# Will this change to a Trainium2 kernel pass its check?

The kernel runs 3 model parts in a row (f5, fnetb, gmlpl) on the 8 cores of one Trainium2 chip. It is written with Tile and Bass and kept as a source tree under src/, which a build step joins into one file. The check builds it, runs it in the instruction-level simulator with the race detector on, and compares the outputs with a reference. The source before the change passes.

## The change

~~~diff
--- a/src/common/norms.py
+++ b/src/common/norms.py
@@ -18,17 +18,15 @@
         rstd(self.env, self.mv[:, 1:2], self.mv[:, 1:2], self.eps)
     def center(self, out, src):
         self.nc.vector.tensor_scalar(out, src, self.mv[:, 0:1], self.mv[:, 1:2], ALU.subtract, ALU.mult)
-    def apply(self, outs, src, gain, bias, tmp):
+    def apply(self, out, src, gain, bias, tmp, rows=None):
         self.nc.vector.scalar_tensor_tensor(tmp, src, self.mv[:, 0:1], gain, ALU.subtract, ALU.mult)
-        for lo, out in outs:
-            hi = lo + out.shape[0]
-            self.nc.vector.scalar_tensor_tensor(out, tmp[lo:hi], self.mv[lo:hi, 1:2], bias[lo:hi], ALU.mult, ALU.add)
+        self.nc.vector.scalar_tensor_tensor(out, tmp, self.mv[:, 1:2], bias, ALU.mult, ALU.add)
+        n, width = 128 // self.G, out.shape[1]
+        for g in range(self.G if rows is not None else 0):
+            self.nc.vector.tensor_copy(rows[:, width * g:width * g + width], out[n * g:n * g + n, :])
 def rstd(env, out, var, eps):
     env.nc.vector.tensor_scalar(out, var, eps, None, ALU.add)
     env.nc.gpsimd.tensor_tensor(out, out, env.consts.minus_half[:, 0:out.shape[1]], ALU.pow)
-def rows_of(tile, groups, width):
-    n = 128 // groups
-    return [(n * g, tile[:, width * g:width * g + width]) for g in range(groups)]
 def plan(tag, groups, first, last):
     return [(f"{tag}_st", 32, first, last), (f"{tag}_ap", 24 * groups, first, last), (f"{tag}_mv", 32, first, last)]
 
--- a/src/common/warm.py
+++ b/src/common/warm.py
@@ -2,6 +2,6 @@
 def warm(env, n, bank=BANK, size=512):
     if n:
         ps, zeros = env.ps("warm", bank), env.consts.zeros
-        for _ in range((3 * n + 1) // 2):
+        for _ in range(n):
             env.nc.tensor.matmul(ps[:, 0:size], zeros[:, 0:128], zeros[:, 0:size], start=True, stop=True)
 
--- a/src/f5/qkv.py
+++ b/src/f5/qkv.py
@@ -23,12 +23,12 @@
     nc, k = env.nc, env.consts
     ps = env.ps("c_ps", 0)
     for i in range(9):
-        left, right = (k.ones[0:1, 0:1], b[0:1, :]) if i == 0 else (m0[:, i - 1:i], w[:, i - 1, :])
-        nc.tensor.matmul(ps[0:1, 0:384], left, right, start=i == 0, stop=i == 8)
-    row = env.sb("c_row", [1, 256], F32)
-    nc.scalar.copy(row[:], ps[0:1, 0:256])
-    row_v = env.sb("c_v", [1, 128])
-    nc.scalar.copy(row_v[:], ps[0:1, 256:384])
+        for g in range(3):
+            left, right = (k.ones[0:1, 0:1], b[0:1]) if i == 0 else (m0[:, i - 1:i], w[:, i - 1])
+            nc.tensor.matmul(ps[32 * g:32 * g + 1, 0:128], left, right[:, 128 * g:128 * g + 128], start=i == 0, stop=i == 8)
+    row, row_v = env.fp("c_row", [1, 256]), env.sb("c_v", [1, 128])
+    for g, out in enumerate((row[:, 0:128], row[:, 128:256], row_v[:])):
+        nc.scalar.copy(out, ps[32 * g:32 * g + 1, 0:128])
     ps = env.ps("c_ps2", 1)
     for i in range(2):
         nc.tensor.matmul(ps[:, i:i + 1], row[0:1, 128 * i:128 * i + 128], k.ones_f[0:1, 0:1], start=True, stop=True)
--- a/src/fnetb/config.py
+++ b/src/fnetb/config.py
@@ -21,7 +21,7 @@
     ("x_next", 1536, "fn0_ffn", "fn1_mix"),
 ]
 for _s, _m, _end in ((0, "fn0_mix", "f5_early"), (1, "fn1_mix", "gm_mix")):
-    PLAN += [(f"uT{_s}", 1536, _m, _m), (f"fn_tmp{_s}", 1536, _m, _m), (f"m_rows{_s}", 1536, _m, _end)] + norms.plan(f"ln_a{_s}", G, _m, _m)
+    PLAN += [(f"uT{_s}", 1536, _m, _m), (f"fn_tmp{_s}", 1536, _m, _m), (f"m_rows{_s}", 1536, _m, _end), (f"m_out{_s}", 768, _m, _m)] + norms.plan(f"ln_a{_s}", G, _m, _m)
     PLAN += [(f"{_k}_a{_s}", 768, "f5_out", _m) for _k in "gb"] + [(f"{_k}_b{_s}", 384, "f5_out", _end) for _k in "gb"]
     for _g in (1, 0):
         _a, _b = (("fn0_ffn", "f5_early"), ("fn1_ffn", "gm_mix" if _g == 0 else "fn1_ffn"))[_s]
@@ -31,7 +31,7 @@
                  (f"{_t}_hidT", 1536, _a, _b), (f"{_t}_part", 3072, _a, _b), (f"{_t}_tmp", 768, _a, _b)]
         PLAN += norms.plan(f"ln_b{_s}{_g}", 4, _a, _b)
 for _g in range(2):
-    PLAN += [(f"x1_all{_g}", 3072, "start", "fn1_mix"), (f"y1_g{_g}", 384, "fn1_ffn", "end"), (f"y1_rows{_g}", 1536, "fn1_ffn", "end"), (f"y1_all{_g}", 3072, "fn1_mix", "end")]
+    PLAN += [(f"x1_all{_g}", 3072, "start", "fn1_mix"), (f"fn0{_g}_out", 384, "fn0_ffn", "f5_early"), (f"fn1{_g}_out", 384, "fn1_ffn", "end"), (f"y1_rows{_g}", 1536, "fn1_ffn", "end"), (f"y1_all{_g}", 3072, "fn1_mix", "end")]
 for _w in WEIGHTS:
     PLAN += _w.plan()
 
--- a/src/fnetb/ffn.py
+++ b/src/fnetb/ffn.py
@@ -16,15 +16,12 @@
     norm = norms.Norm(env, f"ln_b{sub}{g}", 4, C.EPS, banks[1], keep_warm)
     norm.measure(ps[:, 0:W])
     norm.root()
-    affine, tmp = w[f"aff{sub}"], env.fp(f"{tag}_tmp", [128, W])
-    args = ps[:, 0:W], affine["gb"][:], affine["bb"][:], tmp[:]
+    affine, tmp, out = w[f"aff{sub}"], env.fp(f"{tag}_tmp", [128, W]), env.sb(f"{tag}_out", [128, W])
+    rows = env.x_next[32 * g:32 * g + 32, :] if sub == 0 else None
+    norm.apply(out[:], ps[:, 0:W], affine["gb"][:], affine["bb"][:], tmp[:], rows)
     if sub == 0:
-        rows = env.x_next[32 * g:32 * g + 32, :]
-        norm.apply(norms.rows_of(rows, 4, W), *args)
         yield ex.gather_rows(f"x1_all{g}", rows)
     else:
-        out = env.sb(f"y1_g{g}", [128, W])
-        norm.apply([(0, out[:])], *args)
         yield out
         result = env.sb(f"y1_rows{g}", [32, C.D])
         for c in range(4):
--- a/src/fnetb/mixing.py
+++ b/src/fnetb/mixing.py
@@ -34,7 +34,7 @@
     for stage in stages:
         env.enter(stage)
     norm.root()
-    x1, aff = env.sb(f"m_rows{sub}", [64, C.D]), w[f"aff{sub}"]
-    norm.apply(norms.rows_of(x1, 2, C.W), ps[:, 0:C.W], aff["ga"][:], aff["ba"][:], env.fp(f"fn_tmp{sub}", [128, C.W])[:])
+    x1, out, aff = env.sb(f"m_rows{sub}", [64, C.D]), env.sb(f"m_out{sub}", [128, C.W]), w[f"aff{sub}"]
+    norm.apply(out[:], ps[:, 0:C.W], aff["ga"][:], aff["ba"][:], env.fp(f"fn_tmp{sub}", [128, C.W])[:], x1)
     return x1
 
--- a/src/gmlpl/config.py
+++ b/src/gmlpl/config.py
@@ -13,7 +13,7 @@
 PLAN = [
     ("wpos", 1024, "f5_out", "gm_mix"), ("wposT", 1024, "fn1_mix", "gm_mix"), ("bpos", 512, "f5_out", "gm_mix"),
     ("g_in", 512, "f5_out", "gm_in"), ("b_in", 512, "f5_out", "gm_in"), ("g_s", 768, "f5_out", "gm_mix"),
-    ("b_s", 768, "f5_out", "gm_mix"), ("in_tmp", 1024, "fn1_ffn", "gm_in"), ("h_rows", 2048, "fn1_ffn", "gm_in"),
+    ("b_s", 768, "f5_out", "gm_mix"), ("in_tmp", 1024, "fn1_ffn", "gm_in"), ("h_out", 512, "fn1_ffn", "gm_in"), ("h_rows", 2048, "fn1_ffn", "gm_in"),
     ("h_all", 4096, "fn1_mix", "gm_in"), ("gm_xT", 4096, "gm_in", "gm_in"), ("side", 1536, "gm_in", "gm_mix"),
     ("side_st", 64, "gm_in", "gm_mix"), ("side_row", 512, "gm_in", "gm_mix"), ("side_got", 512, "fn1_mix", "gm_mix"),
     ("side_ev", 384, "gm_in", "gm_mix"), ("side_mv", 32, "gm_in", "gm_mix"), ("side_rs", 32, "gm_in", "gm_mix"), ("side_tmp", 1536, "gm_mix", "gm_mix"),
--- a/src/gmlpl/enter.py
+++ b/src/gmlpl/enter.py
@@ -17,6 +17,6 @@
     norm.measure(ps[:, 0:256])
     norm.root()
     h = env.sb("h_rows", [32, C.D])
-    norm.apply(norms.rows_of(h, 4, 256), ps[:, 0:256], g_in[:], b_in[:], env.fp("in_tmp", [128, 256])[:])
+    norm.apply(env.sb("h_out", [128, 256])[:], ps[:, 0:256], g_in[:], b_in[:], env.fp("in_tmp", [128, 256])[:], h)
     return ex.gather_rows("h_all", h[:])
 
~~~

## Review

The diff adds planned tiles (m_out, fn0_out, h_out), drops y1_g, and changes the warm count, the c_ps matmuls and Norm.apply. Starting from the word PLAN in the diff: which files consume these plan entries, and where are env.sb, env.fp and env.ps defined?

~~~text
$ grep -rnE 'PLAN|def (sb|fp|ps|enter|plan)\b|y1_g|c_row|c_v\b|c_ps' src
src/gmlpl/config.py:13:PLAN = [
src/gmlpl/config.py:25:    PLAN += _w.plan()
src/schedule.py:15:    plan = consts.PLAN + f5_config.PLAN + fnetb_config.PLAN + gmlpl_config.PLAN
src/common/stream.py:51:    def plan(self):
src/common/consts.py:6:PLAN = [
src/common/env.py:10:    def enter(self, stage):
src/common/env.py:14:    def sb(self, name, shape, dtype=BF):
src/common/env.py:16:    def fp(self, name, shape):
src/common/env.py:18:    def ps(self, name, bank, shape=(128, 512), dtype=F32):
src/common/ffn.py:81:def plan(tag, width, hidden, first, last):
src/common/norms.py:32:def plan(tag, groups, first, last):
src/fnetb/config.py:19:PLAN = [
src/fnetb/config.py:24:    PLAN += [(f"uT{_s}", 1536, _m, _m), (f"fn_tmp{_s}", 1536, _m, _m), (f"m_rows{_s}", 1536, _m, _end)] + norms.plan(f"ln_a{_s}", G, _m, _m)
src/fnetb/config.py:25:    PLAN += [(f"{_k}_a{_s}", 768, "f5_out", _m) for _k in "gb"] + [(f"{_k}_b{_s}", 384, "f5_out", _end) for _k in "gb"]
src/fnetb/config.py:30:        PLAN += [(f"m{_s}_all{_g}", 3072, _first, _b), (f"m{_s}_got{_g}", 3072, _first, _b), (f"{_t}_xT", 3072, _a, _b),
src/fnetb/config.py:32:        PLAN += norms.plan(f"ln_b{_s}{_g}", 4, _a, _b)
src/fnetb/config.py:34:    PLAN += [(f"x1_all{_g}", 3072, "start", "fn1_mix"), (f"y1_g{_g}", 384, "fn1_ffn", "end"), (f"y1_rows{_g}", 1536, "fn1_ffn", "end"), (f"y1_all{_g}", 3072, "fn1_mix", "end")]
src/fnetb/config.py:36:    PLAN += _w.plan()
src/fnetb/ffn.py:26:        out = env.sb(f"y1_g{g}", [128, W])
src/f5/config.py:29:PLAN = [
src/f5/config.py:39:    ("c_row", 1024, "f5_qkv", "f5_qkv"), ("c_col", 32, "f5_qkv", "f5_qkv"), ("c_v", 256, "f5_qkv", "f5_att"),
src/f5/config.py:53:    PLAN += [(f"gate_a_{_n}", 4 * _w, "f5_att", _b), (f"gate_f_{_n}", 4 * _w, "f5_att", _b), (f"x_{_n}", 2 * _w, "f5_front", _b),
src/f5/config.py:58:    PLAN += norms.plan(f"ln_{_n}", _g.G, "f5_out", _b) + ffn.plan(_n, _w, 2 * _w, "f5_out", _b)
src/f5/config.py:60:    PLAN += _w.plan()
src/f5/qkv.py:24:    ps = env.ps("c_ps", 0)
src/f5/qkv.py:28:    row = env.sb("c_row", [1, 256], F32)
src/f5/qkv.py:30:    row_v = env.sb("c_v", [1, 128])
src/f5/qkv.py:32:    ps = env.ps("c_ps2", 1)
~~~

The plan entries are gathered at src/schedule.py:15, and sb, fp and ps are defined in src/common/env.py:14-18. From that line 15: how does src/schedule.py order the stages and hand the gathered plan to the memory placement?

~~~text
$ cat -n src/schedule.py | sed -n '1,70p'
1	from src.common import consts
2	from src.common.arena import Arena
3	from src.common.env import Env
4	from src.common.exchange import round_of
5	from src.common.order import run as run_to_end
6	from src.common.stream import Stream
7	from src.common.warm import warm
8	from src.f5 import config as f5_config, layer as f5
9	from src.fnetb import config as fnetb_config, layer as fnetb, mixing
10	from src.gmlpl import config as gmlpl_config, layer as gmlpl, tables as gmlpl_tables
11	STAGES = ["start", "x0", "x1", "f5_mod", "f5_front", "f5_qkv", "f5_att", "f5_out", "f5_norm", "f5_ffn",
12	          "fn0_mix", "fn0_ffn", "f5_early", "fn1_mix", "fn1_ffn", "fn1_early", "gm_in", "gm_mix", "gm_out", "end"]
13	LIMIT = 212800
14	def run(tc, ins, outs):
15	    plan = consts.PLAN + f5_config.PLAN + fnetb_config.PLAN + gmlpl_config.PLAN
16	    with tc.sbuf_pool(name="sbuf", bufs=1) as sbuf, tc.psum_pool(name="psum", bufs=1) as psum:
17	        env = Env(tc, ins, outs, Arena(sbuf, psum, plan, STAGES, LIMIT))
18	        env.stream = Stream(env)
19	        biases = {**f5.BIASES, **fnetb.BIASES, **gmlpl.BIASES}
20	        rows = [("f5_mod", name, lambda env, n=name: env.stream.row(n, env.ins[biases[n]])) for name in biases]
21	        late = [("f5_out", "late consts", lambda env: env.consts.late(env))]
22	        env.loads = f5.HEAD + rows + f5.LOADS + late + fnetb.LOADS + gmlpl.LOADS
23	        with tc.manual_schedule():
24	            with round_of(env, {**f5_config.BUFFERS, **fnetb_config.FIRST_BUFFERS}) as ex:
25	                env.consts = consts.Consts(env, lambda: env.enter("start"))
26	                env.enter("x0")
27	                env.enter("x1")
28	                every, late, early = f5.run(env, ex)
29	                fillers = (lambda: (f5.store_late(env, every), warm(env, 8)), lambda: env.enter("f5_early"))
30	                x = fnetb.first(env, ex, lambda s: every[:, s, :], [every], late, fillers)
31	                early = run_to_end(early)
32	            with round_of(env, {**f5_config.REST_BUFFERS, **fnetb_config.LAST_BUFFERS, **gmlpl_config.BUFFERS}) as ex:
33	                tail(env, ex, mixing.run(env, 1, *x, ("fn1_mix",)), late, early)
34	def tail(env, ex, x1, late, early):
35	    env.enter("fn1_ffn")
36	    hot, cold = fnetb.last(env, ex, 1, x1, (0, 1, 2, 3, 4)), fnetb.last(env, ex, 0, x1, (5, 6, 0, 1, 5))
37	    next(hot)
38	    next(cold)
39	    env.w["pos"] = gmlpl_tables.token_weights(env, *env.w["gm_pos"])
40	    warm(env, 12)
41	    next(hot)
42	    next(cold)
43	    y1 = next(hot)
44	    gm = gmlpl.run(env, ex, y1)
45	    next(gm)
46	    next(cold)
47	    f5.send_rest(ex, late, early)
48	    next(gm)
49	    next(hot, None)
50	    next(gm)
51	    f5.store_rest(env, ex)
52	    next(gm)
53	    next(cold)
54	    next(cold, None)
55	    for g in (1, 0):
56	        fnetb.store_set(env, ex, g)
57	    next(gm, None)
~~~

Stages run from start to end at src/schedule.py:11-12, the plan goes into Arena with LIMIT 212800, and warm is issued at lines 29 and 40. Following Norm.apply and warm from the diff: which lines call them, rows_of or x_next, and where does Arena start?

~~~text
$ grep -rnE '\.apply\(|Norm\(|rows_of|\.center\(|x_next|warm\(|keep_warm|def (place|pack|enter|claim|tile|get|release|bank|__init__)\b|class Arena' src
src/gmlpl/enter.py:15:    warm(env, 2)
src/gmlpl/enter.py:16:    norm = norms.Norm(env, "ln_in", 4, C.EPS, 1, 4)
src/gmlpl/enter.py:20:    norm.apply(norms.rows_of(h, 4, 256), ps[:, 0:256], g_in[:], b_in[:], env.fp("in_tmp", [128, 256])[:])
src/gmlpl/spatial.py:34:    warm(env, 8)
src/schedule.py:29:                fillers = (lambda: (f5.store_late(env, every), warm(env, 8)), lambda: env.enter("f5_early"))
src/schedule.py:40:    warm(env, 12)
src/common/warm.py:2:def warm(env, n, bank=BANK, size=512):
src/common/section.py:4:    def __init__(self, env, name, tiles):
src/common/arena.py:29:class Arena:
src/common/arena.py:30:    def __init__(self, sbuf, psum, plan, stages, limit):
src/common/arena.py:34:    def tile(self, name, shape, dtype):
src/common/arena.py:41:    def bank(self, name, first, shape=(128, 512), dtype=mybir.dt.float32):
src/common/split.py:6:    def __init__(self, env, tag, n_blocks, banks):
src/common/split.py:12:    def bank(self, s):
src/common/stream.py:13:    def __init__(self, env):
src/common/stream.py:39:    def __init__(self, tile, view, ones):
src/common/stream.py:46:    def __init__(self, name, n_k, width, step, first, last):
src/common/consts.py:23:    def __init__(self, env, urgent):
src/common/env.py:5:    def __init__(self, tc, ins, outs, arena):
src/common/env.py:10:    def enter(self, stage):
src/common/ffn.py:8:    def __init__(self, env, tag, groups, width, hidden, banks):
src/common/exchange.py:4:    def __init__(self, env, cc, buffers):
src/common/norms.py:4:    def __init__(self, env, tag, groups, eps, bank, keep_warm=0):
src/common/norms.py:5:        self.env, self.nc, self.tag, self.G, self.eps, self.bank, self.keep_warm = env, env.nc, tag, groups, eps, bank, keep_warm
src/common/norms.py:14:        warm(self.env, self.keep_warm)
src/common/norms.py:29:def rows_of(tile, groups, width):
src/fnetb/mixing.py:30:    warm(env, 2)
src/fnetb/mixing.py:31:    norm = norms.Norm(env, f"ln_a{sub}", 2, C.EPS, 3, 4)
src/fnetb/mixing.py:38:    norm.apply(norms.rows_of(x1, 2, C.W), ps[:, 0:C.W], aff["ga"][:], aff["ba"][:], env.fp(f"fn_tmp{sub}", [128, C.W])[:])
src/fnetb/config.py:21:    ("x_next", 1536, "fn0_ffn", "fn1_mix"),
src/fnetb/layer.py:13:    env.x_next = env.sb("x_next", [64, C.D])
src/fnetb/layer.py:22:    return lambda s: got[s // 2][:, s % 2, :], list(got.values()), env.x_next
src/fnetb/layer.py:24:    return ffn.run(env, ex, 1, g, x1, banks, in_steps=g == 0, keep_warm=3 * g)
src/fnetb/ffn.py:4:def run(env, ex, sub, g, x1, banks, in_steps=False, keep_warm=0):
src/fnetb/ffn.py:16:    norm = norms.Norm(env, f"ln_b{sub}{g}", 4, C.EPS, banks[1], keep_warm)
src/fnetb/ffn.py:22:        rows = env.x_next[32 * g:32 * g + 32, :]
src/fnetb/ffn.py:23:        norm.apply(norms.rows_of(rows, 4, W), *args)
src/fnetb/ffn.py:27:        norm.apply([(0, out[:])], *args)
src/build.py:44:    def __init__(self, name):
src/build.py:181:    def place(name):
(52 lines in all)
~~~

Norm.apply is called at enter.py:20, mixing.py:38 and fnetb/ffn.py:23 and 27; Arena starts at src/common/arena.py:29. Following the plan from that grep: how does Arena choose offsets, and what happens above LIMIT?

~~~text
$ cat -n src/common/arena.py | sed -n '1,60p'
1	import random
2	from concourse import mybir
3	ALIGN = 32
4	BANK = 2048
5	def fit(plan, stages, order):
6	    placed, out = [], {}
7	    for i in order:
8	        name, size, first, last = plan[i]
9	        a, b = stages.index(first), stages.index(last)
10	        size, at = -(-size // ALIGN) * ALIGN, 0
11	        for lo, hi, x, y in sorted(placed):
12	            if x <= b and a <= y and lo < at + size and at < hi:
13	                at = hi
14	        placed.append((at, at + size, a, b))
15	        out[name] = at
16	    return out, max(hi for _, hi, _, _ in placed)
17	def solve(plan, stages, limit):
18	    assert len({e[0] for e in plan}) == len(plan), "two entries share a name"
19	    assert all(stages.index(a) <= stages.index(b) for _, _, a, b in plan), "an entry ends before it starts"
20	    for seed in range(200):
21	        rnd = random.Random(seed)
22	        weight = [e[1] * (1 + (0.5 * rnd.random() if seed else 0)) for e in plan]
23	        out, end = fit(plan, stages, sorted(range(len(plan)), key=lambda i: -weight[i]))
24	        if end <= limit:
25	            return out
26	    raise AssertionError(f"no fit within {limit}; bytes per stage: {peaks(plan, stages)}")
27	def peaks(plan, stages):
28	    return {s: sum(size for _, size, a, b in plan if stages.index(a) <= i <= stages.index(b)) for i, s in enumerate(stages)}
29	class Arena:
30	    def __init__(self, sbuf, psum, plan, stages, limit):
31	        self.sbuf, self.psum = sbuf, psum
32	        self.offsets = solve(plan, stages, limit)
33	        self.sizes = {name: size for name, size, _, _ in plan}
34	    def tile(self, name, shape, dtype):
35	        words = 1
36	        for n in shape[1:]:
37	            words *= n
38	        size = words * mybir.dt.size(dtype)
39	        assert size <= self.sizes[name], f"{name}: {size} bytes, {self.sizes[name]} planned"
40	        return self.sbuf.tile(shape, dtype, name=name, offset=self.offsets[name])
41	    def bank(self, name, first, shape=(128, 512), dtype=mybir.dt.float32):
42	        return self.psum.tile(list(shape), dtype, name=name, offset=first * BANK)
~~~

The function fit places entries first-fit in arena.py:5-16, sharing bytes only when stage ranges miss each other, and solve raises at line 26 if 200 seeds exceed the limit. From schedule.py:28-51, where f5 sends and stores late: which f5 tiles are still read at late points?

~~~text
$ cat -n src/f5/layer.py | sed -n '1,80p'
1	from src.common.order import run as run_to_end
2	from src.common.warm import warm
3	from src.fnetb import tables as fnetb_tables
4	from src.f5.attention import Attention
5	from src.f5 import block, config as C, front, modulation, qkv, rope
6	BIASES = {"bo": "f5_b_o", "bup": "f5_b_up", "bdown": "f5_b_down"}
7	HEAD = [
8	    ("start", "mod", modulation.load), ("start", "rope", rope.load), *C.X.entries("f5_x"),
9	    *C.WMOD.entries("f5_w_mod"), ("x1", "qkv", qkv.load), *C.WO.entries("f5_w_o"),
10	]
11	LOADS = [
12	    *C.WUP.entries("f5_w_up"), ("f5_front", "own", lambda env: {g.name: block.load_rows(env, g) for g in (C.LATE, C.EARLY)}),
13	    *C.WDOWN.entries("f5_w_down"),
14	]
15	def head(env, ex, heads):
16	    w = env.w
17	    stage, fills = front.run(env, w["x"]), qkv.fills(env, heads)
18	    next(stage)
19	    s = modulation.silu(env, w["mod"][0])
20	    next(stage)
21	    sc = modulation.silu_column(env, s)
22	    for _ in range(2):
23	        warm(env, 1)
24	        next(fills, None)
25	        next(stage)
26	    rows = modulation.compute(env, ex, sc, w["wmod"], w["mod"][1])
27	    tables = rope.tables(env, *w["rope"])
28	    for _ in range(2):
29	        next(fills, None)
30	        next(stage)
31	        warm(env, 2)
32	    run_to_end(fills)
33	    next(stage)
34	    warm(env, 2)
35	    xT = run_to_end(stage)
36	    cols, scale, landed = modulation.columns(env, rows)
37	    env.stream.hold(landed)
38	    for name in ("f5_mod", "f5_front", "f5_qkv"):
39	        env.enter(name)
40	    wm, m0 = qkv.scale_rows(env, w["qkv"][0], cols)
41	    col, row_v = qkv.constants(env, *w["qkv"], m0)
42	    qkv.Projection(env, xT, wm, col, *tables, heads[:2]).run()
43	    return Attention(env, *heads, xT, wm, row_v), rows, (scale, cols[:, 24:32], scale, cols)
44	def run(env, ex):
45	    w = env.w
46	    heads = qkv.open_heads(env)
47	    attention, rows, columns = head(env, ex, heads)
48	    env.enter("f5_att")
49	    mixed = attention.run()
50	    both = modulation.halves(env, rows)
51	    got = {name: ex.scatter(f"got_{name}", mixed[name][:]) for name in ("late", "early")}
52	    gates = {g.name: [modulation.spread(env, both, g, m, name, i) for i, (m, name) in enumerate(((2, "gate_a"), (5, "gate_f")))]
53	             for g in (C.LATE, C.EARLY)}
54	    warm(env, 4)
55	    late = block.run(env, C.LATE, got["late"], w["own"]["late"], gates["late"], columns, w, (0, 1, 2, 3, 3, 7), 5)
56	    early = block.run(env, C.EARLY, got["early"], w["own"]["early"], gates["early"], columns, w, (4, 5, 6, 6, 6, 0), 0)
57	    next(late)
58	    env.enter("f5_out")
59	    next(late)
60	    next(late)
61	    next(early)
62	    env.enter("f5_norm")
63	    next(late)
64	    env.consts.finish(env, w["late consts"])
65	    env.enter("f5_ffn")
66	    y_late = next(late)
67	    every = ex.gather_rows("y_late_all", y_late[:, 0:768], (0, 1))
68	    run_to_end(late)
69	    for _ in range(3):
70	        next(early)
71	    w["ct"] = fnetb_tables.token_tables(env, w["ct_rows"])
72	    return every, y_late, early
73	def send_rest(ex, y_late, y_early):
74	    ex.gather_rows("y_early_all", y_early[:], (0,))
75	    ex.gather_rows("y_late_end", y_late[:, 768:1024], (0, 1))
76	def store_late(env, every):
77	    block.store(env, C.LATE, every, 0, 768)
78	def store_rest(env, ex):
79	    block.store(env, C.LATE, ex["y_late_end"], 768, 256)
80	    block.store(env, C.EARLY, ex["y_early_all"], 0, 1024)
~~~

Lines 38-42 of f5/layer.py enter f5_mod, f5_front and f5_qkv, then call qkv.scale_rows, constants and Projection; the tile spans of store_late and store_rest were not shown. Following qkv.constants from line 41: which shapes, partitions and banks do its operands and neighbours use?

~~~text
$ cat -n src/f5/qkv.py | sed -n '1,75p'
1	from src.common.env import ACT, ALU, F32
2	from src.common.section import Section
3	from src.f5 import config as C
4	def load(env):
5	    w, b = env.sb("wqkv", [128, 8, 384]), env.sb("bqkv", [1, 384])
6	    env.stream.load(w, [(w[:, :, 128 * i:128 * i + 128], env.ins[f"f5_w_{name}"].rearrange("(k p) n -> p k n", p=128)) for i, name in enumerate("qkv")])
7	    env.stream.load(b, [(b[0:1, 128 * i:128 * i + 128], env.ins[f"f5_b_{name}"].rearrange("(a n) -> a n", a=1)) for i, name in enumerate("qkv")], env.nc.scalar)
8	    return w, b
9	def scale_rows(env, w, cols):
10	    nc = env.nc
11	    g1 = env.sb("mod1", [128, 8], F32)
12	    nc.vector.tensor_scalar(g1[:], cols[:, 8:16], 1.0, None, ALU.add)
13	    m0 = env.sb("mod0", [128, 8])
14	    nc.vector.tensor_copy(m0[:], cols[:, 0:8])
15	    wm = env.sb("wqkv_m", [128, 8, 384])
16	    for i in range(8):
17	        if i % 4 == 3:
18	            nc.scalar.activation(wm[:, i, :], w[:, i, :], ACT.Copy, scale=g1[:, i:i + 1])
19	        else:
20	            nc.vector.tensor_scalar(wm[:, i, :], w[:, i, :], g1[:, i:i + 1], None, ALU.mult)
21	    return wm, m0
22	def constants(env, w, b, m0):
23	    nc, k = env.nc, env.consts
24	    ps = env.ps("c_ps", 0)
25	    for i in range(9):
26	        left, right = (k.ones[0:1, 0:1], b[0:1, :]) if i == 0 else (m0[:, i - 1:i], w[:, i - 1, :])
27	        nc.tensor.matmul(ps[0:1, 0:384], left, right, start=i == 0, stop=i == 8)
28	    row = env.sb("c_row", [1, 256], F32)
29	    nc.scalar.copy(row[:], ps[0:1, 0:256])
30	    row_v = env.sb("c_v", [1, 128])
31	    nc.scalar.copy(row_v[:], ps[0:1, 256:384])
32	    ps = env.ps("c_ps2", 1)
33	    for i in range(2):
34	        nc.tensor.matmul(ps[:, i:i + 1], row[0:1, 128 * i:128 * i + 128], k.ones_f[0:1, 0:1], start=True, stop=True)
35	    col = env.sb("c_col", [128, 2], F32)
36	    nc.scalar.copy(col[:], ps[:, 0:2])
37	    return col, row_v
38	def open_heads(env):
39	    q, k = [[env.sb(f"{name}_a{h}", [128, C.T]) for h in range(2)] for name in "qk"]
40	    return q, k, env.sb("v_a", [128, 6, 2, 65])
41	def fills(env, heads):
42	    q, k, v = heads
43	    todo = [(v[:, :, :, 64:65], 1.0)]
44	    for h in range(2):
45	        todo += [(q[h][64:128, :], 0.0), (k[h][64:128, :], 0.0), (k[h][64:65, :], 1.0)]
46	    for i, (tile, value) in enumerate(todo):
47	        env.nc.gpsimd.memset(tile, value)
48	        if i % 2:
49	            yield
50	class Projection:
51	    def __init__(self, env, xT, wm, col, cosT, sinT, rope, heads):
52	        self.env, self.nc, self.xT, self.wm, self.col, self.heads = env, env.nc, xT, wm, col, heads
53	        self.cosT, self.sinT, self.rope = cosT, sinT, rope
54	        self.b = [env.sb(f"{name}_b", [128, C.T]) for name in "qk"]
55	        self.c = [env.sb(f"rope_c{u}", [128, 384]) for u in range(2)]
56	        self.s = [env.sb(f"rope_s{u}", [128, 384]) for u in range(2)]
57	        self.p_ps = [env.ps(f"qk_ps{u}", 2 + u) for u in range(2)]
58	        self.r_ps = [env.ps(f"rot_ps{u}", 4 + u) for u in range(2)]
59	        self.free_p, self.free_r = [None, None], [None, None]
60	    def project(self, s, i, u):
61	        at = slice(384 * u, 384 * u + 384)
62	        s.need("pe", self.free_p[u])
63	        for k in range(8):
64	            mm = self.nc.tensor.matmul(self.p_ps[u][:, 0:384], self.wm[:, k, 128 * i:128 * i + 128], self.xT[:, k, at], start=k == 0, stop=k == 7)
65	        s.need("act", s.mark("pe", mm))
66	        take = self.nc.scalar.activation(self.b[i][:, at], self.p_ps[u][:, 0:384], ACT.Identity, bias=self.col[:, i:i + 1])
67	        self.free_p[u] = s.mark("act", take)
68	        return self.free_p[u]
69	    def rotate(self, s, i, u, ready):
70	        at, vector = slice(384 * u, 384 * u + 384), self.nc.vector
71	        s.need("pe", ready, self.free_r[u])
72	        mm = self.nc.tensor.matmul(self.r_ps[u][:, 0:384], self.rope[:, 0:128], self.b[i][:, at], start=True, stop=True)
73	        swapped = s.mark("pe", mm)
74	        s.need("dve", ready)
75	        vector.tensor_tensor(self.c[u][:], self.b[i][:, at], self.cosT[:, at], ALU.mult)
~~~

constants keeps one accumulating row at partition 0 of bank 0, and the change splits it over partitions 0, 32 and 64; c_row stays float32. Following plan from arena.py: what is the size and stage range of each planned tile, so the bytes per stage can be summed against 212800?

~~~text
$ grep -rnE '[0-9A-Za-z_]+, (f?"(start|x0|x1|f5_[a-z]+|fn0_[a-z]+|fn1_[a-z]+|gm_[a-z]+)"|_a, _b|_m, _|_first, _b), ?("|_)?|return \[\(f?"?\{|for _[a-z], |PLAN =|return \[\(|_a, _b = |for _n' src
src/gmlpl/config.py:8:WSIDE = Blocks("wside", 8, MINE, 8, "f5_out", "gm_in")
src/gmlpl/config.py:9:WGATE = Blocks("wgate", 8, MINE, 8, "f5_out", "gm_in")
src/gmlpl/config.py:10:WOUT = Blocks("wout", 3, D, 3, "f5_norm", "gm_out")
src/gmlpl/config.py:13:PLAN = [
src/gmlpl/config.py:14:    ("wpos", 1024, "f5_out", "gm_mix"), ("wposT", 1024, "fn1_mix", "gm_mix"), ("bpos", 512, "f5_out", "gm_mix"),
src/gmlpl/config.py:15:    ("g_in", 512, "f5_out", "gm_in"), ("b_in", 512, "f5_out", "gm_in"), ("g_s", 768, "f5_out", "gm_mix"),
src/gmlpl/config.py:16:    ("b_s", 768, "f5_out", "gm_mix"), ("in_tmp", 1024, "fn1_ffn", "gm_in"), ("h_rows", 2048, "fn1_ffn", "gm_in"),
src/gmlpl/config.py:17:    ("h_all", 4096, "fn1_mix", "gm_in"), ("gm_xT", 4096, "gm_in", "gm_in"), ("side", 1536, "gm_in", "gm_mix"),
src/gmlpl/config.py:18:    ("side_st", 64, "gm_in", "gm_mix"), ("side_row", 512, "gm_in", "gm_mix"), ("side_got", 512, "fn1_mix", "gm_mix"),
src/gmlpl/config.py:19:    ("side_ev", 384, "gm_in", "gm_mix"), ("side_mv", 32, "gm_in", "gm_mix"), ("side_rs", 32, "gm_in", "gm_mix"), ("side_tmp", 1536, "gm_mix", "gm_mix"),
src/gmlpl/config.py:20:    ("side_n", 1536, "gm_mix", "gm_mix"), ("gateT", 1536, "gm_in", "gm_mix"), ("zT", 1536, "gm_mix", "gm_out"),
src/gmlpl/config.py:21:    ("gm_part", 4096, "gm_out", "gm_out"), ("gm_got", 4096, "fn1_mix", "gm_out"), ("y2", 2048, "gm_out", "gm_out"),
src/gmlpl/config.py:22:    ("y2_all", 4096, "fn1_mix", "end"),
src/gmlpl/config.py:23:] + norms.plan("ln_in", 4, "fn1_ffn", "gm_in")
src/common/cores.py:9:        return [(tile[:], view[:, 0])]
src/common/cores.py:11:    return [(tile[n * h:n * h + n, :], view[h]) for h in range(pieces)]
src/common/stream.py:52:        return [(f"{self.name}.{i}", 2 * self.step * self.width, first, self.last) for i, first in enumerate(self.first)]
src/common/stream.py:55:        return [(stage, self.name, lambda env, stage=stage: self.load(env, env.ins[key], stage, engine)) for stage in stages]
src/common/packed.py:26:    return [(ident[0:src.shape[0], rows.start:rows.stop], src[:, lo:lo + width], 0, width)]
src/common/consts.py:6:PLAN = [
src/common/consts.py:7:    ("picks", 4 * WIDTH, "start", "end"), ("ident", 256, "start", "end"), ("ones", 1024, "start", "end"),
src/common/consts.py:8:    ("ones_f", 64, "start", "end"), ("zeros", 1024, "start", "end"), ("minus_half", 32, "start", "end"),
src/common/consts.py:9:    ("fold_f", 256, "f5_out", "f5_ffn"), ("fold", 128, "f5_out", "end"), *((name, size, "start", "end") for name, size in BIAS_BYTES.items()),
src/common/ffn.py:82:    return [(f"{tag}_xT", 2 * width, first, last), (f"{tag}_hid", 2 * hidden, first, last), (f"{tag}_hidT", 2 * hidden, first, last)]
src/common/norms.py:31:    return [(n * g, tile[:, width * g:width * g + width]) for g in range(groups)]
src/common/norms.py:33:    return [(f"{tag}_st", 32, first, last), (f"{tag}_ap", 24 * groups, first, last), (f"{tag}_mv", 32, first, last)]
src/fnetb/config.py:11:COS_D = Blocks("cd", 6, D, 3, "f5_att", "fn1_mix")
src/fnetb/config.py:12:SIN_D = Blocks("sd", 6, D, 3, "f5_att", "fn1_mix")
src/fnetb/config.py:19:PLAN = [
src/fnetb/config.py:20:    ("ct_rows", 1024, "f5_out", "f5_ffn"), ("st_rows", 1024, "f5_out", "f5_ffn"), ("ct", 1024, "f5_out", "fn1_mix"),
src/fnetb/config.py:21:    ("x_next", 1536, "fn0_ffn", "fn1_mix"),
src/fnetb/config.py:23:for _s, _m, _end in ((0, "fn0_mix", "f5_early"), (1, "fn1_mix", "gm_mix")):
src/fnetb/config.py:25:    PLAN += [(f"{_k}_a{_s}", 768, "f5_out", _m) for _k in "gb"] + [(f"{_k}_b{_s}", 384, "f5_out", _end) for _k in "gb"]
src/fnetb/config.py:27:        _a, _b = (("fn0_ffn", "f5_early"), ("fn1_ffn", "gm_mix" if _g == 0 else "fn1_ffn"))[_s]
src/fnetb/config.py:34:    PLAN += [(f"x1_all{_g}", 3072, "start", "fn1_mix"), (f"y1_g{_g}", 384, "fn1_ffn", "end"), (f"y1_rows{_g}", 1536, "fn1_ffn", "end"), (f"y1_all{_g}", 3072, "fn1_mix", "end")]
src/f5/config.py:20:WMOD = Blocks("wmod", 8, 768, 2, "x1", "f5_front")
src/f5/config.py:22:WO = Blocks("wo", 8, D, 4, "f5_mod", "f5_out")
src/f5/config.py:23:WUP = Blocks("wup", 8, HID, 1, "f5_mod", "f5_early")
src/f5/config.py:24:WDOWN = Blocks("wdown", 16, D, 4, "f5_front", "f5_early")
src/f5/config.py:29:PLAN = [
(67 lines in all)
~~~

The gmlpl and consts lists were printed whole, with the values of WIDTH and BIAS_BYTES still missing, fnetb's only in part, and f5's only up to its head at src/f5/config.py:29, so stage sums could not be taken. From that head: what are the sizes and spans of the f5 tiles that overlap fn0_mix, fn0_ffn, f5_early, fn1_mix and fn1_ffn?

~~~text
$ cat -n src/f5/config.py | sed -n '1,62p'
1	from src.common import ffn, norms
2	from src.common.cores import EIGHT
3	from src.common.env import BF, F32
4	from src.common.stream import Blocks
5	T, D, HID, HEADS, DH = 768, 1024, 2048, 2, 64
6	EPS = 1e-6
7	SHARDS = {
8	    "f5_w_mod": (None, EIGHT), "f5_b_mod": (EIGHT,),
9	    "f5_w_q": (None, EIGHT), "f5_w_k": (None, EIGHT), "f5_w_v": (None, EIGHT),
10	    "f5_b_q": (EIGHT,), "f5_b_k": (EIGHT,), "f5_b_v": (EIGHT,),
11	}
12	class Group:
13	    def __init__(self, name, first, n_sets):
14	        self.name, self.first, self.n_sets = name, first, n_sets
15	        self.slots = 2 * n_sets
16	        self.rows = 32 * n_sets
17	        self.G = 128 // self.rows
18	        self.W = D // self.G
19	LATE, EARLY = Group("late", 1, 2), Group("early", 0, 1)
20	WMOD = Blocks("wmod", 8, 768, 2, "x1", "f5_front")
21	X = Blocks("x", 6, D, 1, ["start", "start", "x0", "x0", "x0", "x0"], "f5_qkv")
22	WO = Blocks("wo", 8, D, 4, "f5_mod", "f5_out")
23	WUP = Blocks("wup", 8, HID, 1, "f5_mod", "f5_early")
24	WDOWN = Blocks("wdown", 16, D, 4, "f5_front", "f5_early")
25	WEIGHTS = [WMOD, X, WO, WUP, WDOWN]
26	BUFFERS = {"mod_rows": ([16, 384], F32), "got_late": ([128, 4, 128], BF), "got_early": ([128, 2, 128], BF),
27	           "y_late_all": ([128, 4, 768], BF)}
28	REST_BUFFERS = {"y_early_all": ([128, 2, 1024], BF), "y_late_end": ([128, 4, 256], BF)}
29	PLAN = [
30	    ("condr", 256, "start", "f5_front"), ("cond_t", 512, "start", "f5_front"),
31	    ("cond_s", 512, "start", "f5_front"), ("cond_c", 32, "start", "f5_front"), ("bmod", 1536, "start", "f5_front"),
32	    ("mod_mine", 1536, "start", "f5_front"), ("mod_rows", 1536, "start", "f5_att"), ("mod_cols", 192, "f5_qkv", "f5_early"),
33	    ("mod_scale", 32, "f5_qkv", "f5_early"), ("mod_hl", 768, "f5_att", "f5_att"), ("mod_pick", 32, "f5_att", "f5_att"),
34	    ("mod1", 32, "f5_qkv", "f5_qkv"), ("mod0", 32, "f5_qkv", "f5_qkv"),
35	    ("xhat0", 2048, "f5_mod", "f5_qkv"), ("xhat1", 2048, "f5_mod", "f5_qkv"), ("x_st0", 64, "f5_mod", "f5_qkv"),
36	    ("x_st1", 64, "f5_mod", "f5_qkv"), ("x_mv0", 32, "f5_mod", "f5_qkv"), ("x_mv1", 32, "f5_mod", "f5_qkv"),
37	    ("xT", 12288, "f5_mod", "f5_att"),
38	    ("wqkv", 6144, "start", "f5_qkv"), ("wqkv_m", 6144, "f5_front", "f5_att"), ("bqkv", 768, "start", "f5_qkv"),
39	    ("c_row", 1024, "f5_qkv", "f5_qkv"), ("c_col", 32, "f5_qkv", "f5_qkv"), ("c_v", 256, "f5_qkv", "f5_att"),
40	    ("cs", 768, "start", "f5_qkv"), ("csT", 1536, "f5_qkv", "f5_qkv"), ("rope", 768, "f5_qkv", "f5_qkv"),
41	    ("rope_f", 1536, "start", "f5_qkv"), ("cosT", 1536, "f5_qkv", "f5_qkv"), ("sinT", 1536, "f5_qkv", "f5_qkv"),
42	    ("q_b", 1536, "f5_qkv", "f5_qkv"), ("k_b", 1536, "f5_qkv", "f5_qkv"),
43	    ("rope_c0", 768, "f5_qkv", "f5_qkv"), ("rope_c1", 768, "f5_qkv", "f5_qkv"),
44	    ("rope_s0", 768, "f5_qkv", "f5_qkv"), ("rope_s1", 768, "f5_qkv", "f5_qkv"),
45	    ("q_a0", 1536, "x1", "f5_att"), ("q_a1", 1536, "x1", "f5_att"),
46	    ("k_a0", 1536, "x1", "f5_att"), ("k_a1", 1536, "x1", "f5_att"),
47	    ("v_a", 1568, "x1", "f5_att"), ("neg_m", 32, "f5_att", "f5_att"),
48	    ("p0", 9216, "f5_att", "f5_att"), ("p1", 9216, "f5_att", "f5_att"), ("rec", 64, "f5_att", "f5_att"),
49	    ("y_late_all", 6144, "start", "f5_early"), ("y_late_end", 2048, "fn1_mix", "gm_in"), ("y_early_all", 4096, "fn1_mix", "gm_in"),
50	]
51	for _g, _b in ((LATE, "f5_ffn"), (EARLY, "f5_early")):
52	    _n, _w = _g.name, _g.W
53	    PLAN += [(f"gate_a_{_n}", 4 * _w, "f5_att", _b), (f"gate_f_{_n}", 4 * _w, "f5_att", _b), (f"x_{_n}", 2 * _w, "f5_front", _b),
54	             (f"mix_{_n}", 256 * _g.slots, "f5_att", "f5_out"), (f"got_{_n}", 256 * _g.slots, "start", "f5_out"),
55	             (f"mixT_{_n}", 16 * _g.rows, "f5_out", "f5_out"), (f"tmp_{_n}", 4 * _w, "f5_out", _b),
56	             (f"x1_{_n}", 4 * _w, "f5_out", _b), (f"h_{_n}", 2 * _w, "f5_out", _b),
57	             (f"y_{_n}", 2048, "f5_ffn", "gm_in")]
58	    PLAN += norms.plan(f"ln_{_n}", _g.G, "f5_out", _b) + ffn.plan(_n, _w, 2 * _w, "f5_out", _b)
59	for _w in WEIGHTS:
60	    PLAN += _w.plan()
~~~

src/f5/config.py:20-60 gave the f5 tiles: wup and wdown stay until f5_early, y_late_end, y_early_all and y_late, y_early until gm_in. From the fnetb diff hunk in its config: what do the sizes and spans of the fnetb tiles and weights add to each late stage?

~~~text
$ cat -n src/fnetb/config.py | sed -n '1,40p'
1	from src.common import norms
2	from src.common.cores import EIGHT
3	from src.common.env import BF
4	from src.common.stream import Blocks
5	T, D, HID, MINE = 512, 768, 3072, 384
6	EPS = 1e-6
7	ROWS, G, W = 64, 2, 384
8	SHARDS = {}
9	for _s in range(2):
10	    SHARDS |= {f"fnetb_w_m{_s}up": (None, EIGHT), f"fnetb_b_m{_s}up": (EIGHT,), f"fnetb_w_m{_s}down": (EIGHT, None)}
11	COS_D = Blocks("cd", 6, D, 3, "f5_att", "fn1_mix")
12	SIN_D = Blocks("sd", 6, D, 3, "f5_att", "fn1_mix")
13	WUP = [Blocks(f"wup{s}", 6, MINE, 6, ("f5_out", "f5_norm")[s], ("f5_early", "gm_mix")[s]) for s in range(2)]
14	WDOWN = [Blocks(f"wdown{s}", 3, D, 3, ("f5_out", "f5_norm")[s], ("f5_early", "gm_mix")[s]) for s in range(2)]
15	WEIGHTS = [COS_D, SIN_D, *WUP, *WDOWN]
16	GATHERED = [128, 2, D], BF
17	FIRST_BUFFERS = {f"{name}{g}": GATHERED for g in (1, 0) for name in ("m0_all", "m0_got", "x1_all")}
18	LAST_BUFFERS = {f"{name}{g}": GATHERED for g in (1, 0) for name in ("m1_all", "m1_got", "y1_all")}
19	PLAN = [
20	    ("ct_rows", 1024, "f5_out", "f5_ffn"), ("st_rows", 1024, "f5_out", "f5_ffn"), ("ct", 1024, "f5_out", "fn1_mix"),
21	    ("x_next", 1536, "fn0_ffn", "fn1_mix"),
22	]
23	for _s, _m, _end in ((0, "fn0_mix", "f5_early"), (1, "fn1_mix", "gm_mix")):
24	    PLAN += [(f"uT{_s}", 1536, _m, _m), (f"fn_tmp{_s}", 1536, _m, _m), (f"m_rows{_s}", 1536, _m, _end)] + norms.plan(f"ln_a{_s}", G, _m, _m)
25	    PLAN += [(f"{_k}_a{_s}", 768, "f5_out", _m) for _k in "gb"] + [(f"{_k}_b{_s}", 384, "f5_out", _end) for _k in "gb"]
26	    for _g in (1, 0):
27	        _a, _b = (("fn0_ffn", "f5_early"), ("fn1_ffn", "gm_mix" if _g == 0 else "fn1_ffn"))[_s]
28	        _first = "start" if _s == 0 else "fn1_mix"
29	        _t = f"fn{_s}{_g}"
30	        PLAN += [(f"m{_s}_all{_g}", 3072, _first, _b), (f"m{_s}_got{_g}", 3072, _first, _b), (f"{_t}_xT", 3072, _a, _b),
31	                 (f"{_t}_hidT", 1536, _a, _b), (f"{_t}_part", 3072, _a, _b), (f"{_t}_tmp", 768, _a, _b)]
32	        PLAN += norms.plan(f"ln_b{_s}{_g}", 4, _a, _b)
33	for _g in range(2):
34	    PLAN += [(f"x1_all{_g}", 3072, "start", "fn1_mix"), (f"y1_g{_g}", 384, "fn1_ffn", "end"), (f"y1_rows{_g}", 1536, "fn1_ffn", "end"), (f"y1_all{_g}", 3072, "fn1_mix", "end")]
35	for _w in WEIGHTS:
36	    PLAN += _w.plan()
~~~

With the fnetb list, fn0_ffn holds 18304 bytes of f5 tiles besides the f5 weights, both fnetb weight sets and 17216 bytes of per-set ffn tiles, likely near the limit, and the change adds 2 x 384 there. From the PLAN at src/common/consts.py:6: what is WIDTH, and how many bytes do picks take in every stage?

~~~text
$ cat -n src/common/consts.py | sed -n '1,50p'
1	import numpy as np
2	from src.common.env import BF, F32
3	from src.common.stream import BIAS_BYTES
4	COLS = {"ident": (0, 128), "same2": (128, 128), "same4": (256, 128), "apart2": (384, 12), "apart4": (396, 24)}
5	WIDTH = 420
6	PLAN = [
7	    ("picks", 4 * WIDTH, "start", "end"), ("ident", 256, "start", "end"), ("ones", 1024, "start", "end"),
8	    ("ones_f", 64, "start", "end"), ("zeros", 1024, "start", "end"), ("minus_half", 32, "start", "end"),
9	    ("fold_f", 256, "f5_out", "f5_ffn"), ("fold", 128, "f5_out", "end"), *((name, size, "start", "end") for name, size in BIAS_BYTES.items()),
10	]
11	def picks():
12	    p = np.arange(128)
13	    m = np.zeros((128, WIDTH), np.float32)
14	    m[:, 0:128] = np.eye(128)
15	    for groups in (2, 4):
16	        n = 128 // groups
17	        lo, _ = COLS[f"same{groups}"]
18	        m[:, lo:lo + 128] = p[:, None] % n == p[None, :] % n
19	        lo, width = COLS[f"apart{groups}"]
20	        m[:, lo:lo + width] = np.repeat(p[:, None] // n == np.arange(groups)[None, :], 6, axis=1)
21	    return m
22	class Consts:
23	    def __init__(self, env, urgent):
24	        nc = env.nc
25	        urgent()
26	        self.zeros = env.sb("zeros", [128, 512])
27	        nc.gpsimd.memset(self.zeros[:], 0.0)
28	        env.bias = {name: env.sb(name, [65, size // 2]) for name, size in BIAS_BYTES.items()}
29	        full = self.picks = env.sb("picks", [128, WIDTH], F32)
30	        env.stream.load(full, [(full[:], nc.inline_tensor(picks(), name="picks")[:, :])], nc.scalar)
31	        cut = {name: full[:, lo:lo + width] for name, (lo, width) in COLS.items()}
32	        self.ident_f, self.same_row = cut["ident"], {1: cut["ident"], 2: cut["same2"], 4: cut["same4"]}
33	        self.apart = {g: cut[f"apart{g}"].rearrange("p (g s) -> p g s", s=6) for g in (2, 4)}
34	        self.ones = env.sb("ones", [128, 512])
35	        nc.vector.memset(self.ones[:], 1.0)
36	        self.ones_f = env.sb("ones_f", [1, 16], F32)
37	        nc.vector.memset(self.ones_f[:], 1.0)
38	        self.minus_half = env.sb("minus_half", [128, 8], F32)
39	        nc.vector.memset(self.minus_half[:], -0.5)
40	        self.ident = env.sb("ident", [128, 128])
41	    def cast(self, env):
42	        env.nc.scalar.copy(self.ident[:], self.ident_f)
43	    def late(self, env):
44	        m = np.zeros((128, 2, 32), np.float32)
45	        for p in range(16):
46	            for q in range(2):
47	                m[p::16, q, 2 * p + q] = 1.0
48	        full = env.sb("fold_f", [128, 64], F32)
49	        env.stream.load(full, [(full[:], env.nc.inline_tensor(m.reshape(128, 64), name="fold_picks")[:, :])])
50	        self.fold = env.sb("fold", [128, 2, 32])
~~~

WIDTH is 420, so picks take 4 x 420 = 1680 bytes; BIAS_BYTES comes from src/common/stream.py and its sizes were not shown. From the split accumulation in qkv.constants: what do the docs say of start flags and of several groups open in one PSUM bank?

~~~text
$ grep -rnE 'start=|start flag|accumulat|[Zz]ero region|partition offset|start(ing)? partition|base partition|multiples? of 32|quadrant' docs
(library or docs, not printed)
~~~

The docs lines did not settle start flags for groups sharing a bank. Hazards: stage bytes over 212800, three open groups in bank 0, partition shifts in the copies. From matmul start in qkv.constants and BIAS_BYTES: which src lines accumulate in row groups, and what are the bias sizes?

~~~text
$ grep -rnE 'start=[^T]|BIAS_BYTES|32 \* [a-z]:32 \* [a-z] \+ 1' src
src/gmlpl/spatial.py:53:            nc.tensor.matmul(ps[:, 0:C.T], norm[:, q, 128 * c:128 * c + 128], wposT[:, q, :], start=False, stop=q == 1)
src/common/split.py:39:                mm = self.nc.tensor.matmul(ps[:, 0:T], w(k, 128 * c, 128), self.xT[:, k].rearrange("p q t -> p (q t)"), start=False, stop=k == n_k - 1)
src/common/stream.py:11:BIAS_BYTES = {"bias": 6144, "bias_gm": 1536}
src/common/packed.py:17:                mm = nc.tensor.matmul(out[g * n:(g + 1) * n, lo:lo + size], left, right, start=opens and k == 0, stop=closes and k == len(terms[g]) - 1)
src/common/packed.py:21:        mm = nc.tensor.matmul(out[lo:lo + 64], left[:, lo:lo + 64], right, start=start, stop=stop)
src/common/consts.py:3:from src.common.stream import BIAS_BYTES
src/common/consts.py:9:    ("fold_f", 256, "f5_out", "f5_ffn"), ("fold", 128, "f5_out", "end"), *((name, size, "start", "end") for name, size in BIAS_BYTES.items()),
src/common/consts.py:28:        env.bias = {name: env.sb(name, [65, size // 2]) for name, size in BIAS_BYTES.items()}
src/fnetb/mixing.py:16:                    mm = nc.tensor.matmul(ps[half][:, j, :], every(slot)[:, f:f + 128], angles, start=slot == 0, stop=slot == 3)
src/f5/attention.py:55:                mm = self.nc.tensor.matmul(ps[:, j, h, :], self.p[h][:, i, cols(g, j)], self.v[:, i, h, :], start=i == 0, stop=i == 5)
src/f5/attention.py:72:                mm = self.nc.tensor.matmul(ps[:, i, :], self.xT[:, k, r], self.wm[:, k, 256:384], start=False, stop=k == 7)
src/f5/qkv.py:27:        nc.tensor.matmul(ps[0:1, 0:384], left, right, start=i == 0, stop=i == 8)
src/f5/qkv.py:64:            mm = self.nc.tensor.matmul(self.p_ps[u][:, 0:384], self.wm[:, k, 128 * i:128 * i + 128], self.xT[:, k, at], start=k == 0, stop=k == 7)
src/f5/modulation.py:33:            nc.tensor.matmul(ps[64 * j:64 * j + 64, 0:384], left, right, start=i == 0, stop=i == 8)
~~~

BIAS_BYTES is 6144 + 1536 = 7680, and packed.py:17 and modulation.py:33 accumulate into row groups at other partitions of one tile; their loop order was not shown. Tile's release rule and the body of mixing were not read. The question left is whether memory, bank 0 and tile lifetimes hold together on the check.

## Verdict

1. Norm.apply now writes a full tile and, when rows are given, copies its groups into rows; qkv.constants splits one accumulated row over partitions 0, 32 and 64; warm issues fewer matmuls; m_out, fn0_out and h_out join the plan, and fn1_out takes y1_g's 384 bytes and span.
2. Memory: arena.py:5-16 separates entries whose stages meet. The sum at fn0_ffn, from the lists read, is about 198000 bytes, bias 7680 included; two outs add 768, below LIMIT 212800 (schedule.py:13). m_out adds 768 in its own mix stage, h_out 512 from fn1_ffn to gm_in, after the f5 weights end at f5_early. A first-fit placement is likely; the seeds were not run.
3. Names: grep shows y1_g in ffn.py:26 and config.py:34, both replaced. Sizes match 2 x W.
4. Lifetime: the new intermediates are read by copies inside apply; fn1_out keeps y1_g's span to end. When m_out0 is allocated relative to x_next (layer.py:13) was not read: open, likely harmless.
5. Bank 0: previously one group at partition 0, now three open groups on separate rows. modulation.py:33 and packed.py:17 use separate row groups, but the start-flag rule was not read: open, and the weightiest risk. Each row starts at i == 0 and stops at i == 8, so the sums likely stay equal.
6. Fewer warm matmuls write zeros to their own tile and likely alter timing alone. Most likely outcome: the check passes.

Forecast: passes.

## The check

~~~text
tile_stack_f5_fnetb_gmlpl.py: 34 modules, 1527 lines
Relative error of output 0 in the simulator: 2.514e-03
Relative error of output 1 in the simulator: 4.624e-03
Relative error of output 2 in the simulator: 6.047e-03
1 passed
~~~

## What the pass rests on

The check passed, with relative errors 2.514e-03, 4.624e-03 and 6.047e-03, and left open why bank 0 holds with three groups. Following the split accumulation in the diff: what are the exact matmul and copy lines of qkv.constants now, with their start and stop flags?

~~~text
$ cat -n src/f5/qkv.py | sed -n '22,38p'
22	def constants(env, w, b, m0):
23	    nc, k = env.nc, env.consts
24	    ps = env.ps("c_ps", 0)
25	    for i in range(9):
26	        for g in range(3):
27	            left, right = (k.ones[0:1, 0:1], b[0:1]) if i == 0 else (m0[:, i - 1:i], w[:, i - 1])
28	            nc.tensor.matmul(ps[32 * g:32 * g + 1, 0:128], left, right[:, 128 * g:128 * g + 128], start=i == 0, stop=i == 8)
29	    row, row_v = env.fp("c_row", [1, 256]), env.sb("c_v", [1, 128])
30	    for g, out in enumerate((row[:, 0:128], row[:, 128:256], row_v[:])):
31	        nc.scalar.copy(out, ps[32 * g:32 * g + 1, 0:128])
32	    ps = env.ps("c_ps2", 1)
33	    for i in range(2):
34	        nc.tensor.matmul(ps[:, i:i + 1], row[0:1, 128 * i:128 * i + 128], k.ones_f[0:1, 0:1], start=True, stop=True)
35	    col = env.sb("c_col", [128, 2], F32)
36	    nc.scalar.copy(col[:], ps[:, 0:2])
37	    return col, row_v
38	def open_heads(env):
~~~

The pass left the meaning of the start flag open, and the docs grep had not settled it. Following the start argument of the qkv.constants matmul: which lines in lib/concourse handle start?

~~~text
$ grep -rnE 'uninitialized|potentially conflicting|accumulate_flag|start_flag|if (not )?(self\.|inst\.|ins\.)?start\b|start: bool|zero_region|pending_zero' lib/concourse
(library or docs, not printed)
~~~

The flags now stand at qkv.py:28, start=i == 0 and stop=i == 8 for each g. The lib grep pointed to bass_primitives_rust.pyi:708-725, where a start argument is declared, and not to its handling. From there: does the text near those lines say what start clears or what False does?

~~~text
$ cat -n lib/concourse/bass_primitives_rust.pyi | sed -n '695,760p'
(library or docs, not printed)
~~~

The stub lists start, stop and skip_group_check for matmul at lines 720-731 and does not say what start clears. Following skip_group_check from line 729: which lib lines describe the group check?

~~~text
$ grep -rnE 'skip_group_check|group check|group_check|[Aa]ccumulation group|psum.*(pending|accumulat)' lib/concourse
(library or docs, not printed)
~~~

The grep described no rule of the check, but it pointed to kernels/einsum.py:718, where accumulation groups are counted per bank and row block, and to a waiver at line 739. From that line: what does einsum.py take a start flag to do to other rows or columns of the bank?

~~~text
$ cat -n lib/concourse/kernels/einsum.py | sed -n '708,748p'
(library or docs, not printed)
~~~

einsum.py:718-731 gives one accumulation group to each pair of bank and row block, started by the first slice of the bank in those rows. That suggests a start per row group in c_ps. The question is whether rows 32 and 64 fail when just row 0 receives start at qkv.py:28.

The start flag at qkv.py:28, given for i == 0 in each g, opens a separate group on rows 0, 32 and 64 of bank 0, so that the first bias matmul of each row overwrites what earlier tiles left there. With start for g == 0 alone, rows 32 and 64 likely add to bytes that c_ps never wrote. The simulator should then refuse the accumulating matmul or the scalar copy at line 31 as a read of unwritten bytes or of another tensor's bytes; rows 0 should stay sound.

~~~diff
--- a/src/f5/qkv.py
+++ b/src/f5/qkv.py
@@ -25,7 +25,7 @@
     for i in range(9):
         for g in range(3):
             left, right = (k.ones[0:1, 0:1], b[0:1]) if i == 0 else (m0[:, i - 1:i], w[:, i - 1])
-            nc.tensor.matmul(ps[32 * g:32 * g + 1, 0:128], left, right[:, 128 * g:128 * g + 128], start=i == 0, stop=i == 8)
+            nc.tensor.matmul(ps[32 * g:32 * g + 1, 0:128], left, right[:, 128 * g:128 * g + 128], start=i == 0 and g == 0, stop=i == 8)
     row, row_v = env.fp("c_row", [1, 256]), env.sb("c_v", [1, 128])
     for g, out in enumerate((row[:, 0:128], row[:, 128:256], row_v[:])):
         nc.scalar.copy(out, ps[32 * g:32 * g + 1, 0:128])
~~~

The check should fail in the simulator with a bad read of c_ps, "uninitialized" or "potentially conflicting", at the g == 1 matmul of qkv.py:28 or the copy at line 31; no deadlock and no RaceCondition should come.

~~~text
tile_stack_f5_fnetb_gmlpl.py: 34 modules, 1527 lines
E   concourse.bass_interp.WorkerFailure: Worker process crashed during simulation: 4 (exit code 1), 7 (exit code 1), 8 (exit code 1)
E   Worker 4 raised RuntimeError: Attempt to read data for psum tensor c_ps_524 (id: 20) accessed memory that's potentially conflicting with
E     - mod_c_414 (debug: Some(OpDebugInfo(OpDebugInfoData { op_name: None, tensorizer_id: None, filename: Some("tile_stack_f5_fnetb_gmlpl.py"), lineno: Some(45), bass_funcname: Some("common_arena__Arena.bank"), kernel_name: Some("test_tile_stack_f5_fnetb_gmlpl:timed_kernel"), 
E    [len(self.mem_ids) = 123]
E   caused by RuntimeError: in instruction I-526: OpDebugInfo(OpDebugInfoData { op_name: None, tensorizer_id: None, filename: Some("tile_stack_f5_fnetb_gmlpl.py"), lineno: Some(911), bass_funcname: Some("f5_qkv__constants"), kernel_name: Some("test_tile_stack_f5_fnetb_gmlpl:timed_kernel"), 
E   (The other workers' errors are in this exception's `raised`, and on stderr.)
1 failed
~~~

## Why

In qkv.constants (src/f5/qkv.py:28), three groups accumulate in c_ps, on rows 0, 32 and 64 of bank 0, and each row's first matmul, at i == 0, carries start. That kernel passed. With start left to g == 0 alone, the check failed inside constants: a read of c_ps met bytes potentially conflicting with mod_c. By docs/trainium-docs/memories/02-psum.md, on TRN2 start=True clears the written bits of one 2 KiB bank, and only in those blocks of 32 partitions that its output touches; in the simulator a start=False matmul raises this error where it would add, the bit being set, onto bytes another tensor last wrote. The runs do not isolate the change's other parts. In these runs, c_ps held where each row it used began with a start matmul, and failed where rows 32 and 64 did not.

Read before the verdict: src/schedule.py:1-70, src/common/arena.py:1-60, src/f5/layer.py:1-80, src/f5/qkv.py:1-75, src/f5/config.py:1-62, src/fnetb/config.py:1-40, src/common/consts.py:1-50.
